# Will this change to a Trainium2 kernel pass its check?

The kernel runs 4 model parts in a row (deberta, fastc, griffin, zamba) on the 8 cores of one Trainium2 chip. It is written with Tile and Bass and kept as a source tree under src/, which a build step joins into one file. The check builds it, runs it in the instruction-level simulator with the race detector on, and compares the outputs with a reference. The source before the change passes.

## The change

~~~diff
--- a/src/common/consts.py
+++ b/src/common/consts.py
@@ -41,6 +41,8 @@
     def core(self):
         core = self.nc.inline_tensor(core_table(), name="core_c")
         return self.table[:], core[bass.ds(self.pid, 1), :].partition_broadcast(P)
+    def turned(self):
+        self.nc.gpsimd.tensor_copy(self.anti[:], self.anti32[:])
     def picks(self):
         dve = self.nc.vector
         for first, count in ((0, 5), (5, 2)):
--- a/src/common/stream.py
+++ b/src/common/stream.py
@@ -25,6 +25,8 @@
         load(g, n, g.loads[n], calm)
 def free(g, n, reader):
     reader.then_inc(g.ring.freed[n % TURNS], 1)
+def sent(g, source):
+    g.nc.sync.clobber_nop([g.nc.sync.lower_ap(source)])
 def arrived(g, first):
     first.then_inc(g.ring.calm, 1)
 def load(g, n, pieces, calm):
--- a/src/deberta/load.py
+++ b/src/deberta/load.py
@@ -1,23 +1,24 @@
 import concourse.bass as bass
 from src.common import stream, window
 from src.common.arena import BF16, P, WEIGHTS, recut
+from src.common.window import ROWS
 from src.deberta.config import E, FC, KC
 from src.deberta.plan import B_A, B_DOWN, B_O, B_UP, G_A, W_DOWN, W_O, W_QKV, W_UP
 RAW = 3 * E * KC
 def first(g):
-    d, small, act = g.deberta, g.sem.small, g.nc.scalar
+    d, act = g.deberta, g.nc.scalar
     d.w_qkv = [g.arena.put(f"raw_{c}", [P, RAW], BF16, WEIGHTS[0] + n * RAW * 2) for n, c in enumerate("qkv")]
     def x(i):
         view = g.ins["deberta_x"][i * 2 * P : (i + 1) * 2 * P, :].rearrange("(i p) f -> p i f", p=P)
-        stream.bring(g, f"de_x{i}", small[4 + i], act, [((d.x0, d.x1, d.x2)[i][:], view)])
-    def w(n, sem):
-        stream.bring(g, f"de_w{n}", sem, act, [(d.w_qkv[n][:], stream.rows_inner(g.ins["deberta_w_" + "qkv"[n]]))])
+        stream.bring(g, f"de_x{i}", g.sem.small[4 + i], act, [((d.x0, d.x1, d.x2)[i][:], view)])
     x(0)
     x(1)
-    w(0, small[2])
+    weights(g, 0, g.nc.sync)
     x(2)
-    w(1, small[3])
-    w(2, g.ring.landed[W_QKV])
+    weights(g, 1, act)
+def weights(g, n, queue):
+    out, sem = g.deberta.w_qkv[n], (g.sem.small[2], g.sem.small[3], g.ring.landed[W_QKV])[n]
+    stream.bring(g, f"de_w{n}", sem, queue, [(out[:], stream.rows_inner(g.ins["deberta_w_" + "qkv"[n]]))])
 def run(g):
     nc, ins, d = g.nc, g.ins, g.deberta
     w = lambda n: ins["deberta_" + n]
@@ -25,22 +26,19 @@
     rows = [(d.rows[i : i + 1, at : at + E], w("b_" + n)[bass.ds(first, E)].unsqueeze(0)) for i, n in enumerate("qkv") for at, first in ((0, odd * P), (E, E))]
     rows += [(d.rows[at : at + k, :], w(n)[:].rearrange("(k p) -> k p", p=P)) for at, n, k in ((G_A, "g_a", KC), (B_A, "b_a", KC), (B_UP, "b_up", FC))]
     stream.bring(g, "de_rows", g.sem.small[0], nc.sync, rows)
-    stream.bring(g, "de_far", g.sem.small[1], nc.sync, [(d.far_a[:], hankel(g, d.far_a, odd * 2, 0)), (d.far_b[:], hankel(g, d.far_b, 1, 384 - 384 * odd))])
-    nc.gpsimd.memset(d.flat[:], 0.0)
-    items = [g.c.core()]
+    stream.bring(g, "de_far", g.sem.small[1], nc.sync, [(d.far_a[:], hankel(g, d.far_a, odd * 2, 0))])
+    weights(g, 2, nc.sync)
+    for t in (d.ka[E:P, :], d.kb[0:E, :], d.mixt[:], d.flat[:]):
+        nc.gpsimd.memset(t, 0.0)
+    items = [(d.far_b[:], hankel(g, d.far_b, 1, 384 - 384 * odd)), g.c.core()]
     items += [(d.xr[at : at + n, :], w("x")[bass.ds(first, n), :]) for first, n, at in window.pieces(g.c.pid)]
     items += [(d.flat[lane : lane + 1, :], w(n)[:].unsqueeze(0)) for n, lane in (("b_o", B_O), ("b_down", B_DOWN))]
     stream.bring(g, "de_small", g.sem.small[7], nc.sync, items)
-    stream.feed(g, W_O, W_UP + 1)
-def clear(g):
-    d = g.deberta
-    for t in (d.ka[E:P, :], d.kb[0:E, :], d.mixt[:]):
-        g.nc.gpsimd.memset(t, 0.0)
-    g.nc.gpsimd.tensor_copy(g.c.anti[:], g.c.anti32[:])
+    stream.feed(g, W_O, W_UP + 2)
 def late(g):
     d = g.deberta
-    stream.feed(g, W_UP + 2, W_UP + 2, 1)
-    items = [(d.wide[:, i, :], g.ins["deberta_" + n][:].unsqueeze(0).partition_broadcast(P)) for i, n in enumerate(("g_a", "b_a", "g_m", "b_m"))]
+    stream.sent(g, d.mixt[:])
+    items = [(d.wide[0:ROWS, i, :], g.ins["deberta_" + n][:].unsqueeze(0).partition_broadcast(ROWS)) for i, n in enumerate(("g_a", "b_a", "g_m", "b_m"))]
     stream.bring(g, "de_wide", g.sem.small[4], g.nc.sync, items)
 def hankel(g, out, row, first):
     far = g.ins["deberta_pos_bias"]
--- a/src/deberta/project.py
+++ b/src/deberta/project.py
@@ -32,15 +32,15 @@
         for i in range(4):
             turn_x(g, i, turned, laid_a, laid_d)
         project(g, 0, Q, (packed, 2), laid_a, laid_d, projected)
+        vectors.turn(g, d.rows, d.cols, COLS, 6, (turned, 5), listed)
         turn_x(g, 4, turned, laid_a, laid_d)
         pack(g, nc.vector, K, packed_d)
         turn_x(g, 5, turned, laid_a, laid_d)
         project(g, 0, K, (packed_d, 2), laid_a, laid_d, projected)
+        finish(g, 0, listed, projected, queried, keyed)
         project(g, 1, Q, (packed, 2), laid_a, laid_d, projected)
-        vectors.turn(g, d.rows, d.cols, COLS, 6, (turned, 7), listed)
         project(g, 1, K, (packed_d, 2), laid_a, laid_d, projected)
-        for j in range(2):
-            finish(g, j, listed, projected, queried, keyed)
+        finish(g, 1, listed, projected, queried, keyed)
         nc.vector.wait_ge(queried, 2)
         nc.vector.tensor_copy(d.qb[:], d.qt[:, bass.ds(g.c.pid_of[nc.vector] % 2 * 384, 384)]).then_inc(queried, 1)
 def pack(g, engine, n, packed):
@@ -57,7 +57,7 @@
     for k in range(KC):
         last = nc.tensor.transpose(bank[:, k, :], (d.x0, d.x1, d.x2)[i // 2][:, i % 2, :].rearrange("p (f k) -> p k f", k=KC)[:, k, :], g.c.eye[:])
     last.then_inc(turned, 1)
-    engine.wait_ge(turned, i + 1)
+    engine.wait_ge(turned, i + 1 + (i >= 4))
     copy(d.xt[:, :, i * P : (i + 1) * P], bank).then_inc(laid, 1)
 def project(g, j, n, packed, laid_a, laid_d, projected):
     pe, d = g.nc.tensor, g.deberta
--- a/src/schedule.py
+++ b/src/schedule.py
@@ -37,7 +37,7 @@
     zamba(g)
 def deberta(g):
     de_project.run(g)
-    de_load.clear(g)
+    g.c.turned()
     fc_load.run(g)
     with Exchange(g.tc, de_sends.heads_outs(g)) as x:
         de_attend.run(g)
@@ -46,9 +46,9 @@
     fc_load.clear(g)
     gr_load.clear(g)
     tables.fetch(g, ACT.Gelu_apprx_tanh)
+    de_load.late(g)
     de_mix.run(g)
-    de_load.late(g)
-    stream.feed(g, 5, 11, 1)
+    stream.feed(g, 5, 11)
     fc_load.prepare(g)
     de_ffn.run(g)
     stream.feed(g, 12, 14)
~~~

## Review

The diff moves DeBERTa loads between queues, moves the memsets of ka, kb, mixt, drops one clear function and changes several waits. The question here is what stream.py does with bring, feed, calm, freed and the semaphores in the old source.

~~~text
$ cat -n src/common/stream.py | sed -n '1,80p'
1	from types import SimpleNamespace
2	from src.common.arena import BF16, P, WEIGHTS, recut
3	UNIT = 2048
4	TURNS = 8
5	PLACES = (
6	    (0, 2, ()), (2, 3, ()), (5, 3, ()), (8, 3, ()), (11, 3, ()), (14, 3, ()),
7	    (17, 3, ()), (20, 3, ()), (23, 2, ()), (25, 2, ()), (0, 2, (0,)), (2, 2, (1,)),
8	    (4, 3, (1, 2)), (7, 3, (2, 3)), (10, 1, (3,)), (11, 2, (4,)), (13, 2, (4, 5)), (15, 2, (5,)),
9	    (17, 2, (6,)), (19, 3, (6, 7)), (22, 3, (7, 8)), (0, 3, (10, 11)), (3, 3, (11, 12)), (6, 2, (12, 13)),
10	    (8, 3, (13, 14)), (11, 3, (15, 16)), (14, 3, (16, 17)), (17, 2, (18,)), (19, 2, (19,)), (21, 2, (19, 20)),
11	    (23, 4, (9, 20)), (0, 4, (21, 22)), (4, 2, (22,)), (6, 2, (23,)),
12	)
13	def ring(nc, tc, arena):
14	    put = lambda n, first, units: arena.put(f"load{n}", [P, units * UNIT], BF16, WEIGHTS[0] + first * UNIT * 2)
15	    return SimpleNamespace(
16	        slots=[put(n, first, units) for n, (first, units, _) in enumerate(PLACES)],
17	        landed=[tc.alloc_semaphore(f"landed{i}") for i in range(TURNS)],
18	        freed=[tc.alloc_semaphore(f"freed{i}") for i in range(TURNS)],
19	        calm=tc.alloc_semaphore("calm"),
20	    )
21	def slot(g, n):
22	    return g.ring.slots[n]
23	def feed(g, first, last, calm=0):
24	    for n in range(first, last + 1):
25	        load(g, n, g.loads[n], calm)
26	def free(g, n, reader):
27	    reader.then_inc(g.ring.freed[n % TURNS], 1)
28	def arrived(g, first):
29	    first.then_inc(g.ring.calm, 1)
30	def load(g, n, pieces, calm):
31	    sp, tensor = g.nc.sync, slot(g, n)
32	    landed = g.ring.landed[n % TURNS]
33	    with g.tc.tile_critical(name=f"load{n}", done={(landed, 16 * len(pieces)): [tensor[:]]}):
34	        if calm:
35	            sp.wait_ge(g.ring.calm, calm)
36	        for m in PLACES[n][2]:
37	            sp.wait_ge(g.ring.freed[m % TURNS], m // TURNS + 1)
38	        for first, view, *rest in pieces:
39	            lane, step = rest or (0, view.shape[-1])
40	            out = tensor[lane : lane + view.shape[0], first : first + 1]
41	            runs = [[step, view.shape[1]]] if len(view.shape) == 3 else []
42	            sp.dma_start(out=recut(out, [out.ap[0], *runs, [1, view.shape[-1]]]), in_=view).then_inc(landed, 16)
43	def rows(w, lo, hi):
44	    return w[lo * P : hi * P, :].rearrange("(k p) n -> p k n", p=P)
45	def cols(w, at, n):
46	    return w[:, at : at + n].rearrange("(k p) n -> p k n", p=P)
47	def rows_inner(w):
48	    return w[:, :].rearrange("(p k) n -> p k n", p=P)
49	def bring(g, name, sem, queue, items):
50	    done = {(sem, 16 * len(items)): list({out.tensor.name: g.arena.whole(out) for out, _ in items}.values())}
51	    with g.tc.tile_critical(name=name, done=done):
52	        for out, view in items:
53	            queue.dma_start(out=out, in_=view).then_inc(sem, 16)
~~~

stream.py lines 33-42 show each feed declares a landed semaphore with 16 per piece, waits on the freed semaphores that PLACES lists, and optionally calm. The question here is how deberta/load.py assigns its semaphores, queues and places in the old source.

~~~text
$ cat -n src/deberta/load.py | sed -n '1,70p'
1	import concourse.bass as bass
2	from src.common import stream, window
3	from src.common.arena import BF16, P, WEIGHTS, recut
4	from src.deberta.config import E, FC, KC
5	from src.deberta.plan import B_A, B_DOWN, B_O, B_UP, G_A, W_DOWN, W_O, W_QKV, W_UP
6	RAW = 3 * E * KC
7	def first(g):
8	    d, small, act = g.deberta, g.sem.small, g.nc.scalar
9	    d.w_qkv = [g.arena.put(f"raw_{c}", [P, RAW], BF16, WEIGHTS[0] + n * RAW * 2) for n, c in enumerate("qkv")]
10	    def x(i):
11	        view = g.ins["deberta_x"][i * 2 * P : (i + 1) * 2 * P, :].rearrange("(i p) f -> p i f", p=P)
12	        stream.bring(g, f"de_x{i}", small[4 + i], act, [((d.x0, d.x1, d.x2)[i][:], view)])
13	    def w(n, sem):
14	        stream.bring(g, f"de_w{n}", sem, act, [(d.w_qkv[n][:], stream.rows_inner(g.ins["deberta_w_" + "qkv"[n]]))])
15	    x(0)
16	    x(1)
17	    w(0, small[2])
18	    x(2)
19	    w(1, small[3])
20	    w(2, g.ring.landed[W_QKV])
21	def run(g):
22	    nc, ins, d = g.nc, g.ins, g.deberta
23	    w = lambda n: ins["deberta_" + n]
24	    odd = g.c.pid % 2
25	    rows = [(d.rows[i : i + 1, at : at + E], w("b_" + n)[bass.ds(first, E)].unsqueeze(0)) for i, n in enumerate("qkv") for at, first in ((0, odd * P), (E, E))]
26	    rows += [(d.rows[at : at + k, :], w(n)[:].rearrange("(k p) -> k p", p=P)) for at, n, k in ((G_A, "g_a", KC), (B_A, "b_a", KC), (B_UP, "b_up", FC))]
27	    stream.bring(g, "de_rows", g.sem.small[0], nc.sync, rows)
28	    stream.bring(g, "de_far", g.sem.small[1], nc.sync, [(d.far_a[:], hankel(g, d.far_a, odd * 2, 0)), (d.far_b[:], hankel(g, d.far_b, 1, 384 - 384 * odd))])
29	    nc.gpsimd.memset(d.flat[:], 0.0)
30	    items = [g.c.core()]
31	    items += [(d.xr[at : at + n, :], w("x")[bass.ds(first, n), :]) for first, n, at in window.pieces(g.c.pid)]
32	    items += [(d.flat[lane : lane + 1, :], w(n)[:].unsqueeze(0)) for n, lane in (("b_o", B_O), ("b_down", B_DOWN))]
33	    stream.bring(g, "de_small", g.sem.small[7], nc.sync, items)
34	    stream.feed(g, W_O, W_UP + 1)
35	def clear(g):
36	    d = g.deberta
37	    for t in (d.ka[E:P, :], d.kb[0:E, :], d.mixt[:]):
38	        g.nc.gpsimd.memset(t, 0.0)
39	    g.nc.gpsimd.tensor_copy(g.c.anti[:], g.c.anti32[:])
40	def late(g):
41	    d = g.deberta
42	    stream.feed(g, W_UP + 2, W_UP + 2, 1)
43	    items = [(d.wide[:, i, :], g.ins["deberta_" + n][:].unsqueeze(0).partition_broadcast(P)) for i, n in enumerate(("g_a", "b_a", "g_m", "b_m"))]
44	    stream.bring(g, "de_wide", g.sem.small[4], g.nc.sync, items)
45	def hankel(g, out, row, first):
46	    far = g.ins["deberta_pos_bias"]
47	    view = far[row : row + 1, bass.ds(first, P)] if isinstance(row, int) else far[bass.ds(row, 1), bass.ds(first, P)]
48	    return recut(view, [[1, P], [1, out.shape[1]]])
49	def slots(g):
50	    d = g.deberta
51	    d.w_o = stream.slot(g, W_O)
52	    d.w_up, d.w_down = ([stream.slot(g, n + i) for i in range(3)] for n in (W_UP, W_DOWN))
~~~

The lines of stream.py do not show the order in which the stages are issued. The question here is what schedule.py runs before and after the DeBERTa stages, and where the feeds 5 to 14 stand.

~~~text
$ cat -n src/schedule.py | sed -n '1,80p'
1	from concourse import mybir
2	from src.common import stream, tables
3	from src.common.arena import BF16, WORK
4	from src.common.consts import Consts
5	from src.common.exchange import Exchange
6	from src.common.window import OWN
7	from src.deberta import attend as de_attend, ffn as de_ffn, load as de_load, mix as de_mix, plan as de_plan, project as de_project, sends as de_sends
8	from src.fastc import attend as fc_attend, close as fc_close, conv as fc_conv, half as fc_half, load as fc_load, plan as fc_plan, project as fc_project, sends as fc_sends
9	from src.griffin import enter as gr_enter, load as gr_load, mlp as gr_mlp, plan as gr_plan, recur as gr_recur, rows as gr_rows, sends as gr_sends
10	from src.zamba import close as za_close, enter as za_enter, load as za_load, mix as za_mix, plan as za_plan, sends as za_sends
11	ACT = mybir.ActivationFunctionType
12	def place(g):
13	    g.loads = de_plan.loads(g.ins) | fc_plan.loads(g.ins) | gr_plan.loads(g.ins)
14	    shift = lambda plan, by: {n: (at + by, *rest) for n, (at, *rest) in plan.items()}
15	    fc_at = max(de_plan.END, za_plan.END)
16	    gr_at = fc_at + fc_plan.END
17	    work = gr_at + gr_plan.END
18	    lay = lambda name, consts, at, plan: g.arena.lay(name, shift(consts, at) | shift(plan, work), WORK)
19	    g.deberta = lay("de", de_plan.CONSTS, 0, de_plan.WORK)
20	    g.fastc = lay("fc", fc_plan.CONSTS, fc_at, fc_plan.WORK)
21	    g.griffin = lay("gr", gr_plan.CONSTS, gr_at, gr_plan.WORK)
22	    g.zamba = lay("za", za_plan.CONSTS, 0, za_plan.WORK)
23	    dram = lambda name, shape: g.nc.dram_tensor(name, shape, BF16)
24	    g.y_all = [dram("y0_all", [8, OWN, 768]), dram("y1_all", [8, OWN, 512]), dram("y2_all", [512, 8, 128])]
25	def run(g):
26	    place(g)
27	    g.c = Consts(g.nc, g.arena)
28	    g.c.index()
29	    de_load.first(g)
30	    g.c.made()
31	    g.loads |= za_plan.loads(g.ins, g.c.pid)
32	    de_load.slots(g)
33	    de_load.run(g)
34	    deberta(g)
35	    fastc(g)
36	    griffin(g)
37	    zamba(g)
38	def deberta(g):
39	    de_project.run(g)
40	    de_load.clear(g)
41	    fc_load.run(g)
42	    with Exchange(g.tc, de_sends.heads_outs(g)) as x:
43	        de_attend.run(g)
44	        de_sends.heads(g, x)
45	    g.c.picks()
46	    fc_load.clear(g)
47	    gr_load.clear(g)
48	    tables.fetch(g, ACT.Gelu_apprx_tanh)
49	    de_mix.run(g)
50	    de_load.late(g)
51	    stream.feed(g, 5, 11, 1)
52	    fc_load.prepare(g)
53	    de_ffn.run(g)
54	    stream.feed(g, 12, 14)
55	    gr_load.run(g)
56	    tables.fetch(g, ACT.Silu)
57	def fastc(g):
58	    fc_half.run(g, 1)
59	    tables.fetch(g, ACT.Exp)
60	    za_load.run(g)
61	    with Exchange(g.tc, fc_sends.keys_outs(g) + de_sends.rows_outs(g)) as x:
62	        fc_project.keys(g)
63	        fc_sends.keys(g, x)
64	        de_sends.rows(g, x, 2)
65	    fc_project.queries(g)
66	    fc_attend.run(g)
67	    stream.feed(g, 15, 18, 2)
68	    fc_load.late(g)
69	    stream.feed(g, 19, 22, 2)
70	    tables.fetch(g, ACT.Sigmoid)
71	    fc_conv.run(g)
72	    stream.feed(g, 23, 24)
73	    fc_half.run(g, 2)
74	    stream.feed(g, 25, 27)
75	def griffin(g):
76	    gr_load.prepare(g)
77	    tables.fetch(g, ACT.Gelu_apprx_tanh)
78	    with Exchange(g.tc, gr_sends.u_outs(g) + fc_sends.rows_outs(g)) as x:
79	        fc_close.run(g)
80	        gr_enter.scale(g)
~~~

The lines of stream.py do not show where DeBERTa tiles lie in memory. The question here is which offsets deberta/plan.py gives ka, kb, mixt, flat, wide, far_a, far_b, rows and xr.

~~~text
$ cat -n src/deberta/plan.py | sed -n '1,80p'
1	from src.common.arena import BF16, F32, P
2	from src.common.stream import cols, rows
3	from src.common.window import LEFT, RIGHT, ROWS
4	from src.deberta.config import D, E, FC, KC, T
5	B_O, B_DOWN = 0, 1
6	B_Q, B_K, B_V, G_A, B_A, B_UP = 0, 1, 2, 3, 9, 15
7	COLS = 39
8	W_QKV, W_O, W_UP, W_DOWN = 0, 1, 2, 5
9	CONSTS = {
10	    "rows": (0, [40, P], BF16),
11	    "cols": (256, [P, 40], F32),
12	    "far_a": (416, [P, 1408], BF16),
13	    "far_b": (3232, [P, 1024], BF16),
14	    "flat": (5280, [P, D], BF16),
15	    "wide": (6816, [P, 4, D], BF16),
16	    "xr": (12960, [ROWS, D], BF16),
17	}
18	END = 14496
19	WORK = {
20	    "x0": (0, [P, 2, D], BF16),
21	    "x1": (3072, [P, 2, D], BF16),
22	    "x2": (6144, [P, 2, D], BF16),
23	    "pt": (0, [P, 2, 6, 384], BF16),
24	    "xt": (9216, [P, KC, T], BF16),
25	    "hid": (9216, [P, FC, ROWS], BF16),
26	    "hi": (14400, [ROWS, D], BF16),
27	    "lo": (15936, [ROWS, D], BF16),
28	    "w": (18432, [P, 3, KC, P], BF16),
29	    "res": (18432, [ROWS, D], F32),
30	    "qt": (23040, [P, T], BF16),
31	    "qb": (24576, [P, 384], BF16),
32	    "cen": (23040, [ROWS, D], BF16),
33	    "ka": (25344, [P, T], BF16),
34	    "x1t": (25344, [P, KC, ROWS], BF16),
35	    "v": (26880, [P, 6, P], BF16),
36	    "y": (26880, [ROWS, D], BF16),
37	    "p": (37088, [P, 3, T], BF16),
38	    "diag": (31488, [P, 2, P], BF16),
39	    "stat": (32000, [P, 9, 4], F32),
40	    "mixt": (32160, [P, LEFT + T + RIGHT], BF16),
41	    "mixr": (33728, [P, 8, ROWS], BF16),
42	    "bn": (35456, [ROWS, 2, 6], F32),
43	    "mv": (35520, [ROWS, 4], F32),
44	    "kb": (35552, [P, T], BF16),
45	}
46	def loads(ins):
47	    w = lambda n: ins["deberta_w_" + n]
48	    out = {}
49	    heads = w("o")[:, :].rearrange("(i h e) n -> e i h n", i=4, h=3)
50	    out[W_O] = [(j * D, heads[:, :, h, :], lane, 2 * D) for j in range(2) for h, lane in ((2 * j, 0), (1, E))]
51	    for i in range(3):
52	        out[W_UP + i] = [(0, cols(w("up"), 1024 * i, 1024))]
53	        out[W_DOWN + i] = [(0, rows(w("down"), 8 * i, 8 * i + 8))]
54	    return out
~~~

The lines of stream.py do not show the transposes and their semaphores. The question here is how project.py counts turned, laid, listed, projected, queried and keyed before the change.

~~~text
$ cat -n src/deberta/project.py | sed -n '1,80p'
1	import concourse.bass as bass
2	from concourse import mybir
3	from src.common import clock, vectors
4	from src.common.arena import BF16, P
5	from src.deberta.config import D, E, KC
6	from src.deberta.plan import B_K, B_Q, COLS
7	Q, K, V = range(3)
8	ACT, ALU = mybir.ActivationFunctionType, mybir.AluOpType
9	def run(g):
10	    nc, d, arena = g.nc, g.deberta, g.arena
11	    turned, projected = g.sem.pe[:2]
12	    laid_a, keyed = g.sem.act[:2]
13	    laid_d, queried, listed, packed_d = g.sem.dve[:4]
14	    packed = g.sem.pool[0]
15	    done = {
16	        (turned, 7): [d.x0[:], d.x1[:], d.x2[:], d.rows[:], g.c.eye[:]],
17	        (laid_a, 3): [d.xt[:], *arena.held(4)],
18	        (laid_d, 3): [d.xt[:], *arena.held(5)],
19	        (packed, 4): [d.w[:], d.w_qkv[Q][:], d.w_qkv[V][:]],
20	        (packed_d, 2): [d.w[:], d.w_qkv[K][:]],
21	        (projected, 4): [d.xt[:], d.w[:], g.c.ones[:]],
22	        (listed, 1): [d.cols[:], *arena.held(6)],
23	        (queried, 2): [d.qt[:], d.cols[:], *arena.held(0, 2)],
24	        (queried, 3): [d.qb[:]],
25	        (keyed, 3): [d.ka[:], *arena.held(1)],
26	        (keyed, 4): [d.kb[:], d.cols[:], *arena.held(3)],
27	    }
28	    with g.tc.tile_critical(name="de_project", done=done):
29	        pack(g, nc.gpsimd, Q, packed)
30	        pack(g, nc.gpsimd, V, packed)
31	        clock.keep(g, 0, 6)
32	        for i in range(4):
33	            turn_x(g, i, turned, laid_a, laid_d)
34	        project(g, 0, Q, (packed, 2), laid_a, laid_d, projected)
35	        turn_x(g, 4, turned, laid_a, laid_d)
36	        pack(g, nc.vector, K, packed_d)
37	        turn_x(g, 5, turned, laid_a, laid_d)
38	        project(g, 0, K, (packed_d, 2), laid_a, laid_d, projected)
39	        project(g, 1, Q, (packed, 2), laid_a, laid_d, projected)
40	        vectors.turn(g, d.rows, d.cols, COLS, 6, (turned, 7), listed)
41	        project(g, 1, K, (packed_d, 2), laid_a, laid_d, projected)
42	        for j in range(2):
43	            finish(g, j, listed, projected, queried, keyed)
44	        nc.vector.wait_ge(queried, 2)
45	        nc.vector.tensor_copy(d.qb[:], d.qt[:, bass.ds(g.c.pid_of[nc.vector] % 2 * 384, 384)]).then_inc(queried, 1)
46	def pack(g, engine, n, packed):
47	    d = g.deberta
48	    w = d.w_qkv[n][:].rearrange("p (k m) -> p k m", k=KC)
49	    engine.tensor_copy(d.w[:, n, :, 0:E], w[:, :, bass.ds(g.c.pid_of[engine] % 2 * P, E)]).then_inc(packed, 1)
50	    engine.tensor_copy(d.w[:, n, :, E:P], w[:, :, E:P]).then_inc(packed, 1)
51	def turn_x(g, i, turned, laid_a, laid_d):
52	    nc, d = g.nc, g.deberta
53	    bank = g.arena.bank(4 + i % 2, BF16)[:, 0:D].rearrange("p (k t) -> p k t", k=KC)
54	    laid, engine, copy = (laid_d, nc.vector, nc.vector.tensor_copy) if i % 2 else (laid_a, nc.scalar, nc.scalar.copy)
55	    if i >= 2:
56	        nc.tensor.wait_ge(laid, i // 2)
57	    for k in range(KC):
58	        last = nc.tensor.transpose(bank[:, k, :], (d.x0, d.x1, d.x2)[i // 2][:, i % 2, :].rearrange("p (f k) -> p k f", k=KC)[:, k, :], g.c.eye[:])
59	    last.then_inc(turned, 1)
60	    engine.wait_ge(turned, i + 1)
61	    copy(d.xt[:, :, i * P : (i + 1) * P], bank).then_inc(laid, 1)
62	def project(g, j, n, packed, laid_a, laid_d, projected):
63	    pe, d = g.nc.tensor, g.deberta
64	    pe.wait_ge(laid_a, 2 + j)
65	    pe.wait_ge(laid_d, 1 + 2 * j)
66	    pe.wait_ge(*packed)
67	    for k in range(KC):
68	        last = pe.matmul(g.arena.bank(2 * j + n)[:, 0:384], lhsT=d.w[:, n, k, :], rhs=d.xt[:, k, j * 384 : j * 384 + 384], start=k == 0, stop=k == KC - 1)
69	    last.then_inc(projected, 1)
70	def finish(g, j, listed, projected, queried, keyed):
71	    nc, d, half = g.nc, g.deberta, slice(j * 384, j * 384 + 384)
72	    for engine in (nc.vector, nc.scalar):
73	        engine.wait_ge(listed, 1)
74	    nc.vector.wait_ge(projected, 2 * j + 1)
75	    nc.vector.tensor_scalar(d.qt[:, half], g.arena.bank(2 * j)[:, 0:384], d.cols[:, B_Q : B_Q + 1], 0.125, ALU.add, ALU.mult).then_inc(queried, 1)
76	    nc.scalar.wait_ge(projected, 2 * j + 2)
77	    for k, lanes in ((d.ka, slice(0, E)), (d.kb, slice(E, P))):
78	        nc.scalar.activation(k[lanes, half], g.arena.bank(2 * j + 1)[lanes, 0:384], ACT.Identity, bias=d.cols[lanes, B_K : B_K + 1]).then_inc(keyed, 1)
~~~

schedule.py lines 40 to 51 and plan.py lines 9 to 45 gave the order and the offsets; project.py counts turned to 7, with rows last before. Hazards to settle: the dropped calm wait of feeds 4 to 11, the wide rows past ROWS, and small[4] reuse. The lines read so far do not show who increments calm or freed, or which tensors read wide, far_a, far_b and the shared semaphores. The question here is where calm, free, arrived, feed and the small semaphores are used over the whole of src/.

~~~text
$ grep -rnE 'stream\.(free|arrived|feed|bring|sent)|\.calm|sem\.small|clobber_nop|small\[' src
src/griffin/recur.py:46:                    stream.free(g, W_U + k, last)
src/griffin/recur.py:48:                    stream.arrived(g, last)
src/griffin/mlp.py:46:                    stream.free(g, W_MLP, last)
src/griffin/mlp.py:60:                stream.arrived(g, last)
src/griffin/mlp.py:79:            stream.free(g, W_DOWN, first)
src/griffin/rows.py:57:                    stream.free(g, W_O + k, last)
src/griffin/rows.py:69:            stream.free(g, W_GATE, first)
src/griffin/load.py:24:    stream.bring(g, "gr_small", g.sem.small[2], g.nc.sync, items)
src/deberta/mix.py:41:                stream.arrived(g, last)
src/deberta/mix.py:44:    stream.free(g, W_O, last)
src/deberta/attend.py:64:                    stream.free(g, W_QKV, last)
src/deberta/load.py:8:    d, small, act = g.deberta, g.sem.small, g.nc.scalar
src/deberta/load.py:12:        stream.bring(g, f"de_x{i}", small[4 + i], act, [((d.x0, d.x1, d.x2)[i][:], view)])
src/deberta/load.py:14:        stream.bring(g, f"de_w{n}", sem, act, [(d.w_qkv[n][:], stream.rows_inner(g.ins["deberta_w_" + "qkv"[n]]))])
src/deberta/load.py:17:    w(0, small[2])
src/deberta/load.py:19:    w(1, small[3])
src/deberta/load.py:27:    stream.bring(g, "de_rows", g.sem.small[0], nc.sync, rows)
src/deberta/load.py:28:    stream.bring(g, "de_far", g.sem.small[1], nc.sync, [(d.far_a[:], hankel(g, d.far_a, odd * 2, 0)), (d.far_b[:], hankel(g, d.far_b, 1, 384 - 384 * odd))])
src/deberta/load.py:33:    stream.bring(g, "de_small", g.sem.small[7], nc.sync, items)
src/deberta/load.py:34:    stream.feed(g, W_O, W_UP + 1)
src/deberta/load.py:42:    stream.feed(g, W_UP + 2, W_UP + 2, 1)
src/deberta/load.py:44:    stream.bring(g, "de_wide", g.sem.small[4], g.nc.sync, items)
src/schedule.py:51:    stream.feed(g, 5, 11, 1)
src/schedule.py:54:    stream.feed(g, 12, 14)
src/schedule.py:67:    stream.feed(g, 15, 18, 2)
src/schedule.py:69:    stream.feed(g, 19, 22, 2)
src/schedule.py:72:    stream.feed(g, 23, 24)
src/schedule.py:74:    stream.feed(g, 25, 27)
src/schedule.py:86:    stream.feed(g, 28, 29, 3)
src/schedule.py:99:    stream.feed(g, 30, 31, 4)
src/schedule.py:121:    stream.feed(g, 32, 33, 5)
src/common/stream.py:29:    first.then_inc(g.ring.calm, 1)
src/common/stream.py:35:            sp.wait_ge(g.ring.calm, calm)
src/common/ffn.py:14:                    stream.free(g, loads[q * 4 + i], last)
src/common/ffn.py:28:            stream.free(g, loads[f], last)
src/fastc/project.py:66:        stream.free(g, W_QKV, last)
src/fastc/conv.py:41:                    stream.free(g, W_MID, last)
src/fastc/conv.py:51:        stream.free(g, W_PW2, last)
src/fastc/attend.py:54:            stream.arrived(g, last)
src/fastc/load.py:17:    stream.bring(g, "fc_small", g.sem.small[8], g.nc.sync, items)
(43 lines in all)
~~~

The lines read so far do not show who reads wide, far_b, flat, mixt, ka, kb and anti. The question here is where wide, far_a, far_b, flat, mixt, ka, kb, cols and anti are read or written over the whole of src/.

~~~text
$ grep -rnE '\.(wide|far_a|far_b|flat|mixt|ka|kb|anti|anti32|cols)\b' src
src/griffin/recur.py:16:        (made, 6): [r.us0[:], r.us1[:], r.w_gate[:], r.w_gate_tail[:], r.flat[:], g.c.ones[:], *arena.held(7)],
src/griffin/recur.py:50:                last = pe.matmul(out, lhsT=r.flat[:, 0:SIDE_BY_SIDE], rhs=g.c.ones[:, 0 : 3 * OWN], start=False, stop=True)
src/griffin/rows.py:20:        (summed, 2): [r.mixr[:], r.tail_mixr[:], r.x[:], r.flat[:], g.c.pick[:], *(t[:] for t in w)],
src/griffin/rows.py:29:        (gained, 1): [r.ht[:], r.cols[:], *arena.held(0)],
src/griffin/rows.py:60:        gain = r.cols[:, G_M : G_M + KD].unsqueeze(2).to_broadcast([128, KD, OWN])
src/griffin/rows.py:67:        first = pe.matmul(out, lhsT=g.c.pick[:, 0, 0:OWN], rhs=r.flat[:, SIDE_BY_SIDE + h * 512 : SIDE_BY_SIDE + (h + 1) * 512], start=True, stop=False)
src/griffin/enter.py:18:        (gained, 2): [r.hst[:], r.cols[:], *g.arena.held(4)],
src/griffin/enter.py:35:            gain = r.cols[:, G_A + i * KI : G_A + (i + 1) * KI].unsqueeze(2).to_broadcast([128, KI, ROWS])
src/griffin/load.py:9:    for t in (r.rows, r.flat, r.w_gate_tail):
src/griffin/load.py:22:    items += [(cut(r.flat, 0, at), own(n)[:, :, CUT:]) for n, at in (("b_r", slice(0, TAIL)), ("b_i", TAIL_AT))]
src/griffin/load.py:23:    items += [(r.flat[0:1, SIDE_BY_SIDE:], w("b_o")[:].unsqueeze(0))]
src/griffin/load.py:33:        (listed, 1): [r.cols[:], *g.arena.held(6)],
src/griffin/load.py:34:        (softened, 3): [r.cols[:]],
src/griffin/load.py:48:        vectors.turn(g, r.rows, r.cols, NCOLS, 6, (turned, 1), listed)
src/griffin/load.py:51:            act.activation(r.decay[:, i : i + 1], r.cols[:, at : at + 1], ACT.Softplus).then_inc(softened, 1)
src/griffin/load.py:53:        dve.tensor_scalar(r.half[:], r.cols[:, B_R : B_R + 2], 0.5, None, ALU.mult).then_inc(halved, 1)
src/deberta/mix.py:13:        (summed, 2): [d.mixr[:], d.w_o[:], d.flat[:], d.xr[:], g.c.pick[:]],
src/deberta/mix.py:20:        (s.fed_d, 4): [d.x1t[:], d.cols[:], *arena.held(4)],
src/deberta/mix.py:29:        norms.flip(g, 0, d.cen[:], parts, d.x1t, d.cols[:, G_A : G_A + KC], d.cols[:, B_A : B_A + KC])
src/deberta/mix.py:34:    bias = lambda out, cols: pe.matmul(out, lhsT=g.c.pick[:, B_O, 0:ROWS], rhs=d.flat[:, cols], start=False, stop=cols is RIGHT)
src/deberta/sends.py:7:    mixt = g.deberta.mixt[:, 0:ROWS]
src/deberta/project.py:22:        (listed, 1): [d.cols[:], *arena.held(6)],
src/deberta/project.py:23:        (queried, 2): [d.qt[:], d.cols[:], *arena.held(0, 2)],
src/deberta/project.py:25:        (keyed, 3): [d.ka[:], *arena.held(1)],
src/deberta/project.py:26:        (keyed, 4): [d.kb[:], d.cols[:], *arena.held(3)],
src/deberta/project.py:40:        vectors.turn(g, d.rows, d.cols, COLS, 6, (turned, 7), listed)
src/deberta/project.py:75:    nc.vector.tensor_scalar(d.qt[:, half], g.arena.bank(2 * j)[:, 0:384], d.cols[:, B_Q : B_Q + 1], 0.125, ALU.add, ALU.mult).then_inc(queried, 1)
src/deberta/project.py:77:    for k, lanes in ((d.ka, slice(0, E)), (d.kb, slice(E, P))):
src/deberta/project.py:78:        nc.scalar.activation(k[lanes, half], g.arena.bank(2 * j + 1)[lanes, 0:384], ACT.Identity, bias=d.cols[lanes, B_K : B_K + 1]).then_inc(keyed, 1)
src/deberta/ffn.py:19:        (lit, FC // 4): [d.cols[:], *arena.held(4, 5, 6, 7)],
src/deberta/ffn.py:20:        (summed, 1): [g.c.ones[:], d.hid[:], d.hi[:], d.lo[:], d.flat[:], g.c.pick[:], g.c.eye[:], *(w[:] for w in d.w_down)],
src/deberta/ffn.py:24:        (shaped, 4): [d.y[:], d.res[:], d.mv[:], d.wide[:], *arena.held(0)],
src/deberta/ffn.py:29:        ffn.rise(g, d.x1t, None, up, d.cols[:, B_UP : B_UP + FC], ACT.Gelu_apprx_tanh, d.hid, (4, 5, 6, 7), {8: W_UP, 16: W_UP + 1}, grouped, lit)
src/deberta/ffn.py:37:            last = pe.matmul(out, lhsT=g.c.pick[:, B_DOWN, 0:ROWS], rhs=d.flat[:, cols], start=False, stop=True)
src/deberta/ffn.py:46:        dve.scalar_tensor_tensor(d.res[:, cols], out, mean, d.wide[0:ROWS, 0, cols], ALU.subtract, ALU.mult).then_inc(kept, 1)
src/deberta/ffn.py:48:    dve.scalar_tensor_tensor(d.res[:], d.res[:], root, d.wide[0:ROWS, 1, :], ALU.mult, ALU.add).then_inc(kept, 1)
src/deberta/ffn.py:57:        dve.scalar_tensor_tensor(d.res[:, cols], out, mean, d.wide[0:ROWS, 2, cols], ALU.subtract, ALU.mult).then_inc(shaped, 1)
src/deberta/ffn.py:61:        dve.scalar_tensor_tensor(d.y[:, cols], d.res[:, cols], root, d.wide[0:ROWS, 3, cols], ALU.mult, ALU.add).then_inc(shaped, 1)
src/deberta/attend.py:17:        (scored, TILES): [d.qt[:], d.qb[:], d.ka[:], d.kb[:], d.far_a[:], d.far_b[:], g.c.anti[:]],
src/deberta/attend.py:24:        (stored, 2): [d.mixt[:], *arena.held(6, 7), d.cols[:]],
(96 lines in all)
~~~

ffn.py lines 46 to 61 read wide in lanes 0 to ROWS. mix.py lines 41 and 44 increment calm and free W_O. The question here is whether mix.py issues anything on the sync queue, as feed 11, written behind de_mix both before and after the change, waits there for freed[1].

~~~text
$ cat -n src/deberta/mix.py | sed -n '1,60p'
1	from src.common import clock, norms, stream
2	from src.common.window import ROWS
3	from src.deberta.config import D, EPS, KC
4	from src.deberta.plan import B_A, B_O, G_A, W_O
5	LEFT, RIGHT = slice(0, 512), slice(512, 768)
6	def sums(g):
7	    return g.arena.bank(0)[0:ROWS, :], g.arena.bank(1)[0:ROWS, 0:256]
8	def run(g):
9	    nc, d, arena = g.nc, g.deberta, g.arena
10	    summed, s = g.sem.pe[0], g.sem.norm
11	    left, right = sums(g)
12	    done = {
13	        (summed, 2): [d.mixr[:], d.w_o[:], d.flat[:], d.xr[:], g.c.pick[:]],
14	        (s.tallied, 4): [d.bn[:]],
15	        (s.rooted, 1): [g.c.root[:]],
16	        (s.shifted, 1): [d.mv[:]],
17	        (s.centred_d, 1): arena.held(0),
18	        (s.centred_a, 1): arena.held(0),
19	        (s.flipped, 2): [d.cen[:], g.c.eye[:], g.c.ones[:], *arena.held(6)],
20	        (s.fed_d, 4): [d.x1t[:], d.cols[:], *arena.held(4)],
21	        (s.fed_a, 2): [d.x1t[:], *arena.held(5)],
22	    }
23	    with g.tc.tile_critical(name="de_mix", done=done):
24	        add_up(g, (left, right), summed)
25	        norms.moments(g, 0, ((left, (summed, 1)), (right, (summed, 2))), d.bn, d.mv, EPS)
26	        norms.centre(g, 0, (("dve", left, d.cen[:, LEFT]), ("act", right, d.cen[:, RIGHT])), d.mv)
27	        clock.keep(g, 6, 7)
28	        parts = ((range(0, 4), 4, (s.centred_d, 1), "dve"), (range(4, 6), 5, (s.centred_a, 1), "act"))
29	        norms.flip(g, 0, d.cen[:], parts, d.x1t, d.cols[:, G_A : G_A + KC], d.cols[:, B_A : B_A + KC])
30	def add_up(g, outs, summed):
31	    pe, d = g.nc.tensor, g.deberta
32	    for out, cols in zip(outs, (LEFT, RIGHT)):
33	        pe.matmul(out, lhsT=g.c.eye[0:ROWS, 0:ROWS], rhs=d.xr[:, cols], start=True, stop=False)
34	    bias = lambda out, cols: pe.matmul(out, lhsT=g.c.pick[:, B_O, 0:ROWS], rhs=d.flat[:, cols], start=False, stop=cols is RIGHT)
35	    bias(outs[0], LEFT)
36	    clock.keep(g, 6, 24)
37	    for out, cols in zip(outs, (LEFT, RIGHT)):
38	        for r in range(8):
39	            last = pe.matmul(out, lhsT=d.mixr[:, r, :], rhs=d.w_o[:, r * D + cols.start : r * D + cols.stop], start=False, stop=cols is LEFT and r == 7)
40	            if cols is LEFT and r == 0:
41	                stream.arrived(g, last)
42	        if cols is LEFT:
43	            last.then_inc(summed, 1)
44	    stream.free(g, W_O, last)
45	    bias(outs[1], RIGHT).then_inc(summed, 1)
~~~

project.py line 40 passes turned, a count and listed to vectors.turn, which was not shown. The question here is which engine vectors.turn waits and copies on.

~~~text
$ cat -n src/common/vectors.py | sed -n '1,40p'
1	from concourse import mybir
2	MULT = mybir.AluOpType.mult
3	def turn(g, rows, cols, count, bank, turned, listed):
4	    sem, value = turned
5	    out = g.arena.bank(bank, rows.dtype)[:, 0:count]
6	    g.nc.tensor.transpose(out, rows[0:count, :], g.c.eye[0:count, 0:count]).then_inc(sem, 1)
7	    g.nc.vector.wait_ge(sem, value)
8	    g.nc.vector.tensor_copy(cols[:, 0:count], out).then_inc(listed, 1)
~~~

mix.py and vectors.py issue nothing on nc.sync in the printed lines; mix.py lines 38 to 44 have PE raise calm in its first W_O product and free W_O in the last. Load 9 shares landed[1] with W_O and lost the calm wait. The question here is what docs/ say of the tile_critical rules and its semaphores.

~~~text
$ grep -rnE tile_critical docs
(library or docs, not printed)
~~~

The grep pointed to 02-tile.md lines 118 to 140. The question here is what a section with done waits for.

~~~text
$ cat -n docs/trainium-docs/programming-models/02-tile.md | sed -n '116,185p'
(library or docs, not printed)
~~~

By 02-tile.md line 157, this core's increments on a semaphore listed in done= wait until the previous section's count on it is complete, which orders loads 8 to 11 behind 0 to 3. The question now is whether the changed kernel comes through the whole check.

## Verdict

1. The change moves loads between queues, moves memsets ahead of de_project, moves one transpose and finish(0), and drops calm from loads 4 to 11.
2. turned: the rows transpose is now fifth, turn_x(4) sixth, turn_x(5) seventh. vectors.turn waits for 5, turn_x for i + 1 + (i >= 4). Counts match; bank 6 is free of turn_x and project. finish(0) needs listed 1, which DVE's copy in vectors.turn raises ahead of it, and projected 1 and 2, which PE gives without it.
3. Shared semaphores: loads 8 to 11 share landed[0] to landed[3] with w_v and loads 1 to 3, and de_wide shares small[4] with de_x0. Calm partly separated them. By 02-tile.md line 157, this core's increments on a semaphore listed in done= wait until the previous section's count on it is complete.
4. Memory: slot 4 is units 11 to 13, the raw weights end at byte 6912, inside units 0 and 1. Slots 10 and 11 still wait for freed[0] and freed[1], raised in attend.py line 64 and mix.py line 44. ffn.py reads wide in lanes 0 to ROWS.
5. Order: feeds 5 to 11 stay behind de_mix in written order, and mix.py issues nothing on SP.
6. The weightiest risk is point 3; it comes out closed.

Forecast: passes.

## The check

~~~text
tile_stack_deberta_fastc_griffin_zamba.py: 47 modules, 2436 lines
Relative error of output 0 in the simulator: 3.128e-03
Relative error of output 1 in the simulator: 4.646e-03
Relative error of output 2 in the simulator: 7.251e-03
Relative error of output 3 in the simulator: 8.437e-03
1 passed
~~~

## What the pass rests on

The check passed with relative errors from 3.128e-03 to 8.437e-03, so the answer held. The rows transpose now raises turned ahead of turn_x(4) and turn_x(5). The question here is whether the added (i >= 4) in turn_x's wait is what keeps their copies behind their transposes.

In turn_x of src/deberta/project.py the engine waits for turned at i + 1 + (i >= 4), since the rows transpose in vectors.turn now makes the fifth increment. Without the added one, Activation's copy of tile 4 waits for 5, which the rows transpose meets, and DVE's copy of tile 5 waits for 6, which the transposes of tile 4 meet. Nothing then orders either copy behind the PE transposes into its own PSUM bank, 4 or 5. The race detector should report an unordered PE write and Activation or DVE read of that bank.

~~~diff
--- a/src/deberta/project.py
+++ b/src/deberta/project.py
@@ -57,7 +57,7 @@
     for k in range(KC):
         last = nc.tensor.transpose(bank[:, k, :], (d.x0, d.x1, d.x2)[i // 2][:, i % 2, :].rearrange("p (f k) -> p k f", k=KC)[:, k, :], g.c.eye[:])
     last.then_inc(turned, 1)
-    engine.wait_ge(turned, i + 1 + (i >= 4))
+    engine.wait_ge(turned, i + 1)
     copy(d.xt[:, :, i * P : (i + 1) * P], bank).then_inc(laid, 1)
 def project(g, j, n, packed, laid_a, laid_d, projected):
     pe, d = g.nc.tensor, g.deberta
~~~

Data race: the build should succeed, and the simulator's race detector should raise RaceCondition on PSUM bank 4 or bank 5, between a PE transpose of de_project and the Activation or DVE copy into xt.

~~~text
tile_stack_deberta_fastc_griffin_zamba.py: 47 modules, 2436 lines
E   concourse.bass_interp.WorkerRaceCondition: Worker process crashed during simulation: 1 (exit code 1), 2 (exit code 1), 3 (exit code 1), 4 (exit code 1), 5 (exit code 1), 6 (exit code 1), 7 (exit code 1), 8 (exit code 1)
E   Worker 1 raised bass_rust.PsumBankConflict: PSUM bank conflict (core 0): Activation READ(bank4) and the earlier PE WRITE(bank4) both use PSUM bank 4, partitions 0-31, and nothing orders them: the earlier instruction is PE instruction #43 and engine Activation is only synchronized with PE instructions through #37. Two engines may not access one 2048-byte PSUM bank within the same 32-partition quadrant at the same time, reads included and whether or not their bytes overlap (here partitions 0-127 on PE and 0-127 on Activation): the bank is one single-ported RAM per partition and the hardware does not arbitrate. On trn2 the NEFF runs to completion and NRT reports TRAINIUM_NC_ERROR_TYPE_PSUM_COLLISION (NRT_EXEC_COMPLETED_WITH_ERR, code 1004), a colliding read can return corrupted data and a colliding Activation or DVE write is mostly dropped; measured for every pairing of a PE write, an Activation read or write and a DVE read or write in one block, clean across quadrants and across banks. Order the two with a semaphore wait, or put them on different banks. (neuron-cc's scheduler fence
E   Prior Instruction I-454 :  PE Matmult out=[dt.bfloat16@bank4_set+640:[[1024, 128], [1, 128]]] in=[dt.bfloat16@timed_kernel/eye_292_set:[[128, 128], [1, 128]], dt.bfloat16@timed_kernel/de_x2_139_set+5:[[1536, 128], [6, 128]]] start_tensor_calc=True stop_tensor_calc=True is_transpose=True tile_size=(128, 128) tile_position=(0, 0)  update:S[pe0]++1 layer=timed_kernel
E   Current Instruction I-456 : ACT TensorCopy wait:S[pe0]>=5 out=[dt.bfloat16@timed_kernel/de_xt_141_set+512:[[4608, 128], [768, 6], [1, 128]]] in=[dt.bfloat16@bank4_set:[[1024, 128], [1, 768]]]  update:S[act0]++1 layer=timed_kernel
E   Prior WRITE AP: PhysicalAccessPattern(ap=[[1024, 128], [1, 128]], offset=640, dtype=dt.bfloat16, dynamic_ap_info=None, memref='bank4', memsetref='bank4_set', shape_register=None, bass_ap=None)
E   Current READ AP: PhysicalAccessPattern(ap=[[1024, 128], [1, 768]], offset=0, dtype=dt.bfloat16, dynamic_ap_info=None, memref='bank4', memsetref='bank4_set', shape_register=None, bass_ap=None)
E   Prior Instruction Traceback:
E     File "test_sim_stack_deberta_fastc_griffin_zamba.py", line 1161, in test_tile_stack_deberta_fastc_griffin_zamba
E       _rtest()
E     File "test_sim_stack_deberta_fastc_griffin_zamba.py", line 867, in test_tile_stack_deberta_fastc_griffin_zamba
E       _ret = tile_stack_deberta_fastc_griffin_zamba_kernel(tc, ins, outs)
E     File "src/main.py:26, in tile_stack_deberta_fastc_griffin_zamba_kernel
E       schedule__run(g)
E     File "src/schedule.py:34, in schedule__run
E       schedule__deberta(g)
E     File "src/schedule.py:39, in schedule__deberta
E       deberta_project__run(g)
E     File "src/deberta/project.py:36, in deberta_project__run
E       deberta_project__turn_x(g, 4, turned, laid_a, laid_d)
E     File "src/deberta/project.py:58, in deberta_project__turn_x
E       last = nc.tensor.transpose(bank[:, k, :], (d.x0, d.x1, d.x2)[i // 2][:, i % 2, :].rearrange("p (f k) -> p k f", k=deberta_config__KC)[:, k, :], g.c.eye[:])
E   Current Instruction Traceback:
E     File "test_sim_stack_deberta_fastc_griffin_zamba.py", line 1161, in test_tile_stack_deberta_fastc_griffin_zamba
E       _rtest()
E     File "test_sim_stack_deberta_fastc_griffin_zamba.py", line 867, in test_tile_stack_deberta_fastc_griffin_zamba
E       _ret = tile_stack_deberta_fastc_griffin_zamba_kernel(tc, ins, outs)
E     File "src/main.py:26, in tile_stack_deberta_fastc_griffin_zamba_kernel
E       schedule__run(g)
E     File "src/schedule.py:34, in schedule__run
E       schedule__deberta(g)
E     File "src/schedule.py:39, in schedule__deberta
E       deberta_project__run(g)
E     File "src/deberta/project.py:36, in deberta_project__run
E       deberta_project__turn_x(g, 4, turned, laid_a, laid_d)
E     File "src/deberta/project.py:61, in deberta_project__turn_x
E       copy(d.xt[:, :, i * common_arena__P : (i + 1) * common_arena__P], bank).then_inc(laid, 1)
E   (The other workers' errors are in this exception's `raised`, and on stderr.)
1 failed
~~~

## Why

In src/deberta/project.py the rows transpose now raises turned fifth, ahead of turn_x(4) and turn_x(5), and turn_x waits for i + 1 + (i >= 4), so the copies of tiles 4 and 5 wait for 6 and 7. With the wait put back to i + 1, Activation's copy of tile 4 waited for 5, and worker 1 reported it unordered against a PE transpose of turn_x(4) on PSUM bank 4. The runs do not isolate the dropped calm waits, stream.sent, the moved memsets or the queue changes.

In the source before the change and in the version that passed, each turn_x copy's wait on turned counted PE's increments through its own tile's last transpose; one fewer for tiles 4 and 5 failed, at tile 4's copy.

Read before the verdict: src/common/stream.py:1-80, src/deberta/load.py:1-70, src/schedule.py:1-80, src/deberta/plan.py:1-80, src/deberta/project.py:1-80, src/deberta/mix.py:1-60, src/common/vectors.py:1-40, docs/trainium-docs/programming-models/02-tile.md:116-185.
